# Will this change to a Trainium2 kernel pass its check?

The kernel runs 3 model parts in a row (ditl, mixerb, mamba370) on the 8 cores of one Trainium2 chip. It is written with Tile and Bass and kept as a source tree under src/, which a build step joins into one file. The check builds it, runs it in the instruction-level simulator with the race detector on, and compares the outputs with a reference. The source before the change passes.

## The change

~~~diff
--- a/src/common/mlp.py
+++ b/src/common/mlp.py
@@ -37,7 +37,7 @@
             src = out[:, 0 : len(tiles) * N].rearrange("p (f r t) -> p f r t", f=len(tiles), r=8)
             part, first = parts[tiles[0] // 4], tiles[0] % 4
             dst = part[:, :, first : first + len(tiles), :].rearrange("p r f t -> p f r t")
-            lane = (dve, act)[i % 2]
+            lane = (dve, act)[bank % 2]
             lane.after(ready)
             m_copy = lane.up(nc.vector.tensor_copy(dst, src) if lane is dve else nc.scalar.copy(dst, src))
             sec.free(m_copy, part)
--- a/src/ditl/ffn.py
+++ b/src/ditl/ffn.py
@@ -13,7 +13,7 @@
         _up(prog, sec, half)
 def down(prog, half, step):
     with prog.section(f"ffn_down_{half}{step}") as sec:
-        _down(prog, sec, half, None, DOWN[2 * step : 2 * step + 2])
+        _down(prog, sec, half, None, DOWN[step : step + 1])
 def _up(prog, sec, half):
     sb, h2, hid, root = prog.sb, prog.sb("h2_all_" + half), prog.sb("hid_" + half), prog.sb("root_all_" + half)
     idle.table(prog, "gelu")
--- a/src/ditl/loads.py
+++ b/src/ditl/loads.py
@@ -22,7 +22,7 @@
     parts = [(mod[:, i : i + 1024], w[:, 2048 + i : 3072 + i]) for i in range(0, 4096, 1024)]
     down = ins["ditl_w_down"]
     mats = [matrix(sb(n), ins["ditl_" + n][:, :], run=1024) for n in ("w_o", "w_up")]
-    return [(mod, parts)] + mats + [matrix(sb("w_dn_0"), down[0:256, :])], [matrix(sb("w_dn_1"), down[256:512, :], run=1024)]
+    return [(mod, parts)] + mats + [matrix(sb(f"w_dn_{i}"), down[256 * i : 256 * i + 256, :]) for i in range(2)]
 def sliced(prog):
     sb, ins, pid = prog.sb, prog.ins, prog.rank["pool"]
     own = [(sb("xo")[32 * i : 32 * i + 32, :], ins["ditl_x"][bass.ds(pid * 32 + 256 * i, 32), :]) for i in range(2)]
--- a/src/mamba370/config.py
+++ b/src/mamba370/config.py
@@ -11,6 +11,6 @@
 DT_BIAS, A_LOG, SKIP = 0, 4, 8
 ENTER_BANK, DT_BANK, TALL, RUN = 0, 2, 16, 32
 U_BANKS, GATE_BANK, DECAY_BANKS, CONV_BANKS = (3, 4, 3, 4), 7, (5, 6), (0, 1)
-LINK_BANK, TURN_BANK, MIX_BANKS = 6, 4, (7, 2)
-OUT, SS_BANK, SUM_BANKS = ((0, (0, 1)), (1, (2, 3)), (5, (4, 5)), (3, (6, 7))), 4, (2, 3)
+LINK_BANK, TURN_BANK, MIX_BANKS = 3, 4, (7, 2)
+OUT, SS_BANK, SUM_BANKS = ((0, (0, 1)), (1, (2, 3)), (6, (4, 5)), (5, (6, 7))), 4, (2, 3)
 
--- a/src/mamba370/plan.py
+++ b/src/mamba370/plan.py
@@ -11,8 +11,8 @@
             decay.mask(prog, h)
         idle.keep_warm(prog, sec, GATE_BANK, 5)
         proj.dt(prog, sec)
+        proj.gate(prog, 0)
         m_tall = norm.tall(prog, sec)
-        proj.gate(prog, 0)
         gates = proj.gate(prog, 1)
         softplus = decay.exponent(prog, sec, m_tall)
         m_dt, m_a = decay.dt(prog, softplus)
@@ -33,7 +33,7 @@
         for tile in (VAL, VAL + 1):
             u[tile] = proj.u_tile(prog, tile, ub[tile - 2])
             ub[tile] = proj.scale_u(prog, tile, u[tile])
-        linked = mixing.link(prog, get_put, fades[3])
+        linked = mixing.link(prog, get_put, ub[VAL])
         for tile in (VAL, VAL + 1):
             both = conv.convolve(prog, tile, ub[tile])
         m_sg = conv.silu_gates(prog, gu)
--- a/src/mixerb/fold.py
+++ b/src/mixerb/fold.py
@@ -13,7 +13,7 @@
                 inst = nc.tensor.matmul(shift[:, m : m + 1], w[:, ft, m * 128 : (m + 1) * 128], bias16[:, ft : ft + 1], start=ft == 0, stop=ft == FT - 1)
         dve.after(pe.up(inst))
         if block == 0:
-            idle.keep_warm(prog, sec, WARM_BANK, 3)
+            idle.keep_warm(prog, sec, WARM_BANK, 5)
         for ft in range(FT):
             gain = col[:, G_C[block] + ft : G_C[block] + ft + 1]
             m = dve.up(nc.vector.tensor_scalar(w[:, ft, :], w[:, ft, :], gain, None, ALU.mult))
--- a/src/schedule.py
+++ b/src/schedule.py
@@ -36,14 +36,16 @@
         fold.scale(prog, 0)
         fold.add_up(prog, 0)
         mixer.mix(prog, 0, sb("y0_all_b"))
+        ffn.down(prog, "a", 0)
         mixer_sums.begin(prog, 0, sb("y0_b")[:, 0:6, :])
+        gains.spread(prog, 1)
+        ffn.down(prog, "a", 1)
         mamba_setup.diagonals(prog)
-        gains.spread(prog, 1)
-        ffn.down(prog, "a", 0)
         mixer.add(prog, 0, "x2", sb("x2_own"))
         load_last(prog)
         fold.scale(prog, 1)
-        ffn.down(prog, "a", 1)
+        for step in (2, 3):
+            ffn.down(prog, "a", step)
         fold.add_up(prog, 1)
         exchange.let_pass("x2_all")
         exchange.scatter_parts("part_a")
@@ -64,7 +66,7 @@
         exchange.settle("sp", ["w_in", "w_om", "cd1", "cu1", "td1", "vec_b"])
         mamba.finish(prog)
 def load_ditl(prog):
-    prog.stream.run("loads_ditl", ditl_loads.rest(prog)[0], after=prog.sb("mod_all_a"))
+    prog.stream.run("loads_ditl", ditl_loads.rest(prog), after=prog.sb("mod_all_a"))
 def load_own(prog):
     vec = prog.sb("vec_b")
     prog.read_rank("pool")
@@ -73,7 +75,7 @@
 def load_down(prog):
     vec = prog.sb("vec_b")
     vectors = vector_rows(vec, mixerb_loads.vectors(prog.ins)) + mamba_loads.vectors(prog, vec)
-    loads = ditl_loads.rest(prog)[1] + [(vec, vectors)] + mixerb_loads.rows(prog) + mixerb_loads.block(prog, 0, run=1024)[0:3]
+    loads = [(vec, vectors)] + mixerb_loads.rows(prog) + mixerb_loads.block(prog, 0, run=1024)[0:3]
     prog.stream.run("loads_down", loads, after=prog.sb("h2_all_b"))
 def load_later(prog):
     loads = mixerb_loads.block(prog, 0)[3:] + mamba_loads.heads(prog) + mixerb_loads.block(prog, 1)[0:3]
~~~

## Review

The change touches schedule.py, ditl loads and ffn, mamba370 config and plan, mixerb fold and common mlp. What is the full order of sections and loads in src/schedule.py before the change?

~~~text
$ cat -n src/schedule.py | sed -n '1,80p'
1	from src.common import consts, idle
2	from src.common.loading import vector_rows
3	from src.common.program import Program
4	from src.ditl import ffn, finish, qkv
5	from src.ditl import loads as ditl_loads
6	from src.ditl import plan as ditl
7	from src.mamba370 import loads as mamba_loads
8	from src.mamba370 import plan as mamba
9	from src.mamba370 import setup as mamba_setup
10	from src.mixerb import fold, gains
11	from src.mixerb import loads as mixerb_loads
12	from src.mixerb import plan as mixer
13	from src.mixerb import sums as mixer_sums
14	def run(tc, ins, outs):
15	    prog = Program(tc, ins, outs)
16	    with tc.manual_schedule(), prog.exchange.open() as handle:
17	        prog.exchange.attach(handle)
18	        sb, exchange = prog.sb, prog.exchange
19	        prog.stream.run("loads_vectors", ditl_loads.vectors(prog), "act")
20	        prog.stream.run("loads_first", ditl_loads.first(prog))
21	        consts.first(prog)
22	        qkv.frame(prog)
23	        ditl.modulate(prog)
24	        load_own(prog)
25	        load_ditl(prog)
26	        ditl.begin(prog)
27	        ditl.attend(prog)
28	        ditl.project(prog)
29	        consts.later(prog)
30	        load_down(prog)
31	        ditl.feed_forward(prog)
32	        exchange.let_pass("y0_all_b")
33	        exchange.gather("y0_rest", sb("y0_b")[:, 6:8, :])
34	        load_later(prog)
35	        gains.spread(prog, 0)
36	        fold.scale(prog, 0)
37	        fold.add_up(prog, 0)
38	        mixer.mix(prog, 0, sb("y0_all_b"))
39	        mixer_sums.begin(prog, 0, sb("y0_b")[:, 0:6, :])
40	        mamba_setup.diagonals(prog)
41	        gains.spread(prog, 1)
42	        ffn.down(prog, "a", 0)
43	        mixer.add(prog, 0, "x2", sb("x2_own"))
44	        load_last(prog)
45	        fold.scale(prog, 1)
46	        ffn.down(prog, "a", 1)
47	        fold.add_up(prog, 1)
48	        exchange.let_pass("x2_all")
49	        exchange.scatter_parts("part_a")
50	        mixer.mix(prog, 1, sb("x2_all"))
51	        idle.table(prog, "exp")
52	        mamba_setup.fold_gain(prog)
53	        mixer_sums.begin(prog, 1, sb("x2_own")[:])
54	        finish.finish(prog, "a")
55	        mixer.add(prog, 1, "y1", sb("y1"))
56	        mamba.share_stats(prog)
57	        exchange.let_pass("y1_all")
58	        exchange.gather("y0_a", sb("y0_a"))
59	        mamba_setup.join(prog)
60	        finish.store(prog, "b")
61	        mamba.run(prog)
62	        mixer_sums.store(prog)
63	        finish.store(prog, "a")
64	        exchange.settle("sp", ["w_in", "w_om", "cd1", "cu1", "td1", "vec_b"])
65	        mamba.finish(prog)
66	def load_ditl(prog):
67	    prog.stream.run("loads_ditl", ditl_loads.rest(prog)[0], after=prog.sb("mod_all_a"))
68	def load_own(prog):
69	    vec = prog.sb("vec_b")
70	    prog.read_rank("pool")
71	    loads = ditl_loads.sliced(prog) + [(vec, mamba_loads.own_taps(prog, vec))] + mixerb_loads.own(prog)
72	    prog.stream.run("loads_own", loads, "pool")
73	def load_down(prog):
74	    vec = prog.sb("vec_b")
75	    vectors = vector_rows(vec, mixerb_loads.vectors(prog.ins)) + mamba_loads.vectors(prog, vec)
76	    loads = ditl_loads.rest(prog)[1] + [(vec, vectors)] + mixerb_loads.rows(prog) + mixerb_loads.block(prog, 0, run=1024)[0:3]
77	    prog.stream.run("loads_down", loads, after=prog.sb("h2_all_b"))
78	def load_later(prog):
79	    loads = mixerb_loads.block(prog, 0)[3:] + mamba_loads.heads(prog) + mixerb_loads.block(prog, 1)[0:3]
80	    prog.stream.run("loads_later", loads, after=prog.sb("y0_all_b"))
~~~

src/schedule.py lines 32-65 place ffn.down a 0 after gains.spread 1 and a 1 after fold.scale 1; the change moves them and splits them in four. How do DOWN, step and the down body in src/ditl/ffn.py work, and what does each step write?

~~~text
$ cat -n src/ditl/ffn.py | sed -n '1,80p'
1	from concourse import mybir
2	from src.common import idle
3	from src.common.mlp import down_parts, rows_of, up_gelu
4	from src.common.elementwise import along
5	from src.ditl.config import FT, OWN
6	ALU = mybir.AluOpType
7	UP_BANKS, DOWN = (0, 1, 2, 3), ((4, (0, 1)), (5, (2, 3)), (6, (4, 5)), (7, (6, 7)))
8	def both(prog, half):
9	    with prog.section("ffn_" + half) as sec:
10	        _down(prog, sec, half, _up(prog, sec, half))
11	def up(prog, half):
12	    with prog.section("ffn_up_" + half) as sec:
13	        _up(prog, sec, half)
14	def down(prog, half, step):
15	    with prog.section(f"ffn_down_{half}{step}") as sec:
16	        _down(prog, sec, half, None, DOWN[2 * step : 2 * step + 2])
17	def _up(prog, sec, half):
18	    sb, h2, hid, root = prog.sb, prog.sb("h2_all_" + half), prog.sb("hid_" + half), prog.sb("root_all_" + half)
19	    idle.table(prog, "gelu")
20	    made = up_gelu(prog, sec, sb("w_up2"), [h2[:, :, ft, :] for ft in range(FT)], hid, sb("b_up")[:], UP_BANKS,
21	                   scale=(root[:].rearrange("p r t -> p (r t)"), sb("pre")))
22	    sec.hold(prog.act, hid, sb("b_up"), sb("pre"))
23	    sec.hold(prog.dve, root, sb("pre"))
24	    sec.hold(prog.pe, h2)
25	    return made
26	def _down(prog, sec, half, made, groups=DOWN):
27	    nc, sb, pool = prog.nc, prog.sb, prog.pool
28	    hid, x1 = sb("hid_" + half), sb("x1_" + half)
29	    w = prog.both("w_dn")
30	    down_parts(prog, sec, rows_of(w[0]) + rows_of(w[1]), hid, prog.both("part_" + half), made, groups)
31	    sec.hold(prog.pe, *w)
32	    if groups[-1] == DOWN[-1]:
33	        m = pool.up(nc.gpsimd.tensor_tensor(x1[:], x1[:], along(sb("gated")[:], OWN), ALU.add))
34	        sec.free(m, x1, sb("gated"))
~~~

src/ditl/ffn.py line 7 gives four DOWN groups on banks 4 to 7; line 16 takes two per step, after the change one. Lines 32-34 run the x1 add on the last group. How does down_parts in src/common/mlp.py order copies, banks and frees?

~~~text
$ cat -n src/common/mlp.py | sed -n '1,70p'
1	from concourse import mybir
2	ALU, ACTF = mybir.AluOpType, mybir.ActivationFunctionType
3	N = 256
4	def up_gelu(prog, sec, w, tiles, hid, bias, banks, scale):
5	    nc, pe, dve = prog.nc, prog.pe, prog.dve
6	    outs, done = [prog.banks.f32(banks[m])[:, 0:N] for m in range(hid.shape[1])], []
7	    for m, out in enumerate(outs):
8	        for k, tile in enumerate(tiles):
9	            inst = nc.tensor.matmul(out, w[:, k, m * 128 : (m + 1) * 128], tile, start=k == 0, stop=k == len(tiles) - 1)
10	        done.append(pe.up(inst))
11	    sec.hold(pe, w)
12	    sec.hold(dve, *(prog.banks.pair(pair) for pair in sorted({b // 2 for b in banks})))
13	    return gelu_scaled(prog, outs, done, scale[0], scale[1], hid, bias)
14	def gelu_scaled(prog, outs, done, factor, pre, hid, bias, first=0):
15	    nc, act, dve = prog.nc, prog.act, prog.dve
16	    made = []
17	    for m, out in enumerate(outs, first):
18	        dve.after(done[m - first])
19	        act.after(dve.up(nc.vector.tensor_tensor(pre[:, m, :], out, factor, ALU.mult)))
20	        made.append(act.up(nc.scalar.activation(hid[:, m, :], pre[:, m, :], ACTF.Gelu_apprx_tanh, bias=bias[:, m : m + 1])))
21	    return made
22	def down_parts(prog, sec, w, hid, parts, made, groups, free=(), midway=None):
23	    nc, pe, act, dve = prog.nc, prog.pe, prog.act, prog.dve
24	    last = hid.shape[1] - 1
25	    for m in range(last + 1):
26	        pe.after(made[m] if made else None)
27	        for i, (bank, tiles) in enumerate(groups):
28	            if m == 0 and i < len(free):
29	                pe.after(free[i])
30	            out = prog.banks.f32(bank)
31	            for k, ft in enumerate(tiles):
32	                inst = nc.tensor.matmul(out[:, k * N : (k + 1) * N], w[m][:, ft * 128 : (ft + 1) * 128], hid[:, m, :],
33	                                        start=m == 0 and k == 0, stop=m == last, skip_group_check=True)
34	            if m < last:
35	                continue
36	            ready = pe.up(inst)
37	            src = out[:, 0 : len(tiles) * N].rearrange("p (f r t) -> p f r t", f=len(tiles), r=8)
38	            part, first = parts[tiles[0] // 4], tiles[0] % 4
39	            dst = part[:, :, first : first + len(tiles), :].rearrange("p r f t -> p f r t")
40	            lane = (dve, act)[i % 2]
41	            lane.after(ready)
42	            m_copy = lane.up(nc.vector.tensor_copy(dst, src) if lane is dve else nc.scalar.copy(dst, src))
43	            sec.free(m_copy, part)
44	            sec.hold(lane, prog.banks.pair(bank // 2))
45	            if midway and i == len(groups) // 2 - 1:
46	                midway()
47	    sec.hold(pe, hid)
48	def rows_of(w):
49	    return [w[:, m, :] for m in range(w.shape[1])]
50	def add_up(prog, sec, out, parts, begun=False):
51	    nc, pe, at = prog.nc, prog.pe, 0
52	    for part in parts:
53	        view = part[:].rearrange("p s f t -> p s (f t)")
54	        n = view.shape[2]
55	        for s in range(8):
56	            inst = nc.tensor.matmul(out[:, at : at + n], prog.sb("ident")[:], view[:, s], start=s == 0 and not begun, stop=s == 7, skip_group_check=begun)
57	        at += n
58	        m = pe.up(inst)
59	        sec.free(m, part)
60	    sec.free(m, prog.sb("ident"))
61	    return m
~~~

mlp.py lines 40-44 pick the copying lane, free the part and hold the bank pair. What do free, hold and section do in src/common/lanes.py?

~~~text
$ cat -n src/common/lanes.py | sed -n '1,39p'
1	ENGINES = ("pe", "act", "dve", "pool")
2	class Lane:
3	    def __init__(self, tc, name, engine):
4	        self.name, self.eng, self.n = name, engine, 0
5	        self.sem = tc.alloc_semaphore("lane_" + name)
6	    def up(self, inst):
7	        inst.then_inc(self.sem, 1)
8	        self.n += 1
9	        return (self, self.n)
10	    def after(self, *marks):
11	        for m in marks:
12	            if m is not None:
13	                self.eng.wait_ge(m[0].sem, m[1])
14	class Section:
15	    def __init__(self, prog, name):
16	        self.prog, self.name, self.done, self.held = prog, name, {}, []
17	    def __enter__(self):
18	        for lane in self.prog.lanes:
19	            lane.n = 0
20	        self.guard = self.prog.tc.tile_critical(name=self.name, done=self.done)
21	        self.guard.__enter__()
22	        return self
23	    def free(self, mark, *tensors):
24	        self.done.setdefault((mark[0].sem, mark[1]), []).extend(t[:] for t in tensors)
25	    def hold(self, lane, *tensors):
26	        self.held.append((lane, tensors))
27	    def loaded(self, sem, count, *tensors):
28	        self.done.setdefault((sem, count), []).extend(t[:] for t in tensors)
29	    def __exit__(self, kind, value, trace):
30	        if kind is None:
31	            for lane, tensors in [h for h in self.held if h[0].n]:
32	                self.free((lane, lane.n), *tensors)
33	            for lane in self.prog.lanes:
34	                if lane.n:
35	                    self.done.setdefault((lane.sem, lane.n), [])
36	        return self.guard.__exit__(kind, value, trace)
37	def make_lanes(tc):
38	    nc = tc.nc
39	    return [Lane(tc, n, e) for n, e in zip(ENGINES, (nc.tensor, nc.scalar, nc.vector, nc.gpsimd))]
~~~

The mamba part changes the order of gate and tall, the anchor of link, and bank numbers. What is the full order in src/mamba370/plan.py?

~~~text
$ cat -n src/mamba370/plan.py | sed -n '1,62p'
1	from src.common import idle
2	from src.mamba370 import conv, decay, mixing, norm, out, proj
3	from src.mamba370.config import DECAY_BANKS, GATE_BANK, GET, HEADS, PUT, VAL
4	def share_stats(prog):
5	    norm.stats(prog)
6	    prog.exchange.gather("rms", prog.sb("rms_mine"))
7	def run(prog):
8	    sb, act, dve = prog.sb, prog.act, prog.dve
9	    with prog.section("mamba") as sec:
10	        for h in (0, 1):
11	            decay.mask(prog, h)
12	        idle.keep_warm(prog, sec, GATE_BANK, 5)
13	        proj.dt(prog, sec)
14	        m_tall = norm.tall(prog, sec)
15	        proj.gate(prog, 0)
16	        gates = proj.gate(prog, 1)
17	        softplus = decay.exponent(prog, sec, m_tall)
18	        m_dt, m_a = decay.dt(prog, softplus)
19	        u = {GET: proj.u_tile(prog, GET)}
20	        m_neg = decay.runs(prog, sec, m_a)
21	        spread = [decay.spread(prog, sec, h) for h in (0, 1)]
22	        fades = [decay.fade(prog, 0, spread[0], m_neg), decay.fade(prog, 1, spread[1])]
23	        gu = proj.scale_gates(prog, gates)
24	        ub = {GET: proj.scale_u(prog, GET, u[GET])}
25	        u[PUT] = proj.u_tile(prog, PUT)
26	        ub[PUT] = proj.scale_u(prog, PUT, u[PUT])
27	        for h, tile in ((2, GET), (3, PUT)):
28	            decay.mask(prog, h, fades[h - 2])
29	            fades.append(decay.fade(prog, h, decay.spread(prog, sec, h)))
30	            both = conv.convolve(prog, tile, ub[tile])
31	        idle.table(prog, "silu")
32	        get_put = conv.silu(prog, GET, both)
33	        for tile in (VAL, VAL + 1):
34	            u[tile] = proj.u_tile(prog, tile, ub[tile - 2])
35	            ub[tile] = proj.scale_u(prog, tile, u[tile])
36	        linked = mixing.link(prog, get_put, fades[3])
37	        for tile in (VAL, VAL + 1):
38	            both = conv.convolve(prog, tile, ub[tile])
39	        m_sg = conv.silu_gates(prog, gu)
40	        values = conv.silu(prog, VAL, both)
41	        turned = mixing.turn_values(prog, values)
42	        mixing.skips(prog, gu, m_neg)
43	        idle.keep_warm(prog, sec, DECAY_BANKS[0], 2)
44	        lf = [mixing.weights(prog, h, linked, fades[h]) for h in range(HEADS)]
45	        m_vdt = mixing.values(prog, turned, m_dt)
46	        mixed = [mixing.heads(prog, i, lf[2 * i + 1], m_vdt) for i in range(2)]
47	        gated, squares = zip(*(mixing.gate(prog, i, mixed[i], m_sg) for i in range(2)))
48	        idle.keep_warm(prog, sec, DECAY_BANKS[0], 1)
49	        out.parts(prog, sec, gated, squares)
50	        idle.table(prog, "exp")
51	        work = [sb(n) for n in ("ub", "gu", "uc", "sg", "dt_pre", "dt_low", "dt", "a", "rate", "neg_run",
52	                                "fade", "lf", "vdt", "m2", "sqm", "diag", "ident", "rms_all")]
53	        for lane in prog.lanes:
54	            sec.hold(lane, *work)
55	        for lane in (act, dve):
56	            sec.hold(lane, *prog.banks.pairs)
57	    prog.exchange.scatter_parts("partu")
58	def finish(prog):
59	    out.finish(prog)
60	    for half in ("_0", "_1"):
61	        prog.exchange.gather("y2" + half, prog.sb("y2_row" + half))
62	    out.store(prog)
~~~

LINK_BANK moves from 6 to 3 in the change. What does src/mamba370/mixing.py write to and read from LINK_BANK, and which waits stand around it?

~~~text
$ cat -n src/mamba370/mixing.py | sed -n '1,51p'
1	from concourse import mybir
2	from src.common.elementwise import along
3	from src.mamba370.config import GET, HEADS, LINK_BANK, MIX_BANKS, PUT, T, TURN_BANK, VAL
4	ALU, ACTF = mybir.AluOpType, mybir.ActivationFunctionType
5	def link(prog, *ready):
6	    nc, sb, pe = prog.nc, prog.sb, prog.pe
7	    uc, out = sb("uc"), prog.banks.f32(LINK_BANK)
8	    pe.after(*ready)
9	    nc.tensor.matmul(out[:, 0:T], uc[:, PUT, 0:128], uc[:, GET, :], start=True, stop=True)
10	    return pe.up(nc.tensor.matmul(out[:, T : T + 128], uc[:, PUT, 128:256], uc[:, GET, 128:256], start=True, stop=True))
11	def turn_values(prog, *ready):
12	    nc, sb, pe = prog.nc, prog.sb, prog.pe
13	    uc, bank = sb("uc"), prog.banks.b16(TURN_BANK)
14	    pe.after(*ready)
15	    for j in range(2):
16	        for i in range(2):
17	            inst = nc.tensor.transpose(bank[:, j * 256 + i * 128 : j * 256 + (i + 1) * 128], uc[:, VAL + i, j * 128 : (j + 1) * 128], sb("ident")[:])
18	    return pe.up(inst)
19	def values(prog, *ready):
20	    nc, sb, dve = prog.nc, prog.sb, prog.dve
21	    dve.after(*ready)
22	    for j in range(2):
23	        src = prog.banks.b16(TURN_BANK)[:, j * 256 : (j + 1) * 256].rearrange("p (h e) -> p h e", h=HEADS)
24	        dst = sb("vdt")[:, j, :].rearrange("p (h e) -> p h e", h=HEADS)
25	        m = dve.up(nc.vector.tensor_tensor(dst, src, along(sb("dt")[:, j, :], 64), ALU.mult))
26	    return m
27	def weights(prog, head, *ready):
28	    nc, sb, dve = prog.nc, prog.sb, prog.dve
29	    dve.after(*ready)
30	    return dve.up(nc.vector.tensor_tensor(sb("lf")[:, head, :], sb("fade")[:, head, :], prog.banks.f32(LINK_BANK)[:, 0:384], ALU.mult))
31	def skips(prog, *free):
32	    nc, sb = prog.nc, prog.sb
33	    prog.pe.after(*free)
34	    for i in range(2):
35	        nc.tensor.matmul(prog.banks.f32(MIX_BANKS[i])[:, 0:T], sb("diag")[:, 16 + i, :], sb("uc")[:, VAL + i, :], start=True, stop=True)
36	def heads(prog, i, *ready):
37	    nc, sb, pe = prog.nc, prog.sb, prog.pe
38	    out, vdt, lf = prog.banks.f32(MIX_BANKS[i]), sb("vdt"), sb("lf")
39	    pe.after(*ready)
40	    for h in (2 * i, 2 * i + 1):
41	        rows = slice(64 * (h % 2), 64 * (h % 2) + 64)
42	        nc.tensor.matmul(out[rows, 0:T], vdt[:, 0, h * 64 : (h + 1) * 64], lf[:, h, 0:T], start=False, stop=False, skip_group_check=True)
43	        inst = nc.tensor.matmul(out[rows, 128:T], vdt[:, 1, h * 64 : (h + 1) * 64], lf[:, h, T:384], start=False, stop=True, skip_group_check=True)
44	    return pe.up(inst)
45	def gate(prog, i, *ready):
46	    nc, sb, act, dve = prog.nc, prog.sb, prog.act, prog.dve
47	    m2 = sb("m2")
48	    dve.after(*ready)
49	    m = dve.up(nc.vector.tensor_tensor(m2[:, i, :], prog.banks.f32(MIX_BANKS[i])[:, 0:T], sb("sg")[:, i, :], ALU.mult))
50	    act.after(m)
51	    return m, act.up(nc.scalar.activation(sb("sqm")[:, i, :], m2[:, i, :], ACTF.Square))
~~~

mixing.py lines 9-10 write LINK_BANK on PE and line 30 reads it on DVE; plan.py line 36 waits get_put and fades 3, after the change get_put and ub of VAL. What does src/mamba370/proj.py do with U_BANKS, GATE_BANK and marks?

~~~text
$ cat -n src/mamba370/proj.py | sed -n '1,33p'
1	from concourse import mybir
2	from src.common.elementwise import across
3	from src.mamba370.config import DT_BANK, GATE_BANK, HEADS, KT, T, U_BANKS, W_DT, W_GATE, W_U
4	from src.mamba370.norm import root
5	ALU = mybir.AluOpType
6	def dt(prog, sec):
7	    nc, sb, pe = prog.nc, prog.sb, prog.pe
8	    y, w, out = sb("y1_all"), sb("w_in"), prog.banks.f32(DT_BANK)
9	    for j in range(2):
10	        for q in range(4):
11	            for ft in range(KT):
12	                nc.tensor.matmul(out[32 * q : 32 * q + 32, j * HEADS : (j + 1) * HEADS], y[:, 4 * j + q, ft, :], w[:, ft, W_DT : W_DT + HEADS],
13	                                 start=ft == 0, stop=ft == KT - 1)
14	    sec.hold(pe, y, w)
15	def channels(prog, out, first):
16	    nc, pe, y, w = prog.nc, prog.pe, prog.sb("y1_all"), prog.sb("w_in")
17	    for ft in range(KT):
18	        inst = nc.tensor.matmul(out, w[:, ft, first : first + 128], y[:, :, ft, :], start=ft == 0, stop=ft == KT - 1)
19	    return pe.up(inst)
20	def u_tile(prog, tile, *free):
21	    prog.pe.after(*free)
22	    return channels(prog, prog.banks.f32(U_BANKS[tile])[:, 0:T], W_U[tile])
23	def gate(prog, i):
24	    return channels(prog, prog.banks.f32(GATE_BANK)[:, i * T : (i + 1) * T], W_GATE + 128 * i)
25	def scale_u(prog, tile, ready):
26	    nc, sb, dve = prog.nc, prog.sb, prog.dve
27	    dve.after(ready)
28	    return dve.up(nc.vector.tensor_tensor(sb("ub")[:, tile, 3 : 3 + T], prog.banks.f32(U_BANKS[tile])[:, 0:T], root(prog), ALU.mult))
29	def scale_gates(prog, ready):
30	    nc, sb, dve = prog.nc, prog.sb, prog.dve
31	    dve.after(ready)
32	    src = prog.banks.f32(GATE_BANK)[:, 0 : 2 * T].rearrange("p (i t) -> p i t", i=2)
33	    return dve.up(nc.vector.tensor_tensor(sb("gu")[:], src, across(root(prog), 2), ALU.mult))
~~~

Which banks does src/mamba370/decay.py write and read, and on which engine do dt, exponent, runs, spread and fade stand?

~~~text
$ cat -n src/mamba370/decay.py | sed -n '1,53p'
1	from concourse import mybir
2	from src.mamba370.config import DECAY_BANKS, DT_BANK, DT_BIAS, HEADS, RUN, TALL
3	ALU, ACTF = mybir.AluOpType, mybir.ActivationFunctionType
4	def exponent(prog, sec, ready):
5	    nc, sb, act, dve = prog.nc, prog.sb, prog.act, prog.dve
6	    pre, low, src, heads = sb("dt_pre"), sb("dt_low"), prog.banks.f32(DT_BANK), sb("heads")
7	    dve.after(ready)
8	    for j in range(2):
9	        m = dve.up(nc.vector.scalar_tensor_tensor(pre[:, j, :], src[:, j * HEADS : (j + 1) * HEADS], src[:, TALL + j : TALL + j + 1],
10	                                                  heads[:, DT_BIAS : DT_BIAS + HEADS], ALU.mult, ALU.add))
11	    dve.after(m)
12	    dve.after(dve.up(nc.vector.tensor_scalar(low[:], pre[:], -1.0, None, ALU.mult)))
13	    act.after(dve.up(nc.vector.tensor_tensor(low[:], low[:], pre[:], ALU.min)))
14	    act.after(act.up(nc.scalar.activation(low[:], low[:], ACTF.Exp)))
15	    sec.hold(dve, heads)
16	    return act.up(nc.scalar.activation(low[:], low[:], ACTF.Ln, bias=1.0))
17	def dt(prog, softplus):
18	    nc, sb, dve = prog.nc, prog.sb, prog.dve
19	    dts = sb("dt")
20	    dve.after(softplus)
21	    m_dt = dve.up(nc.vector.scalar_tensor_tensor(dts[:], sb("dt_pre")[:], 0.0, sb("dt_low")[:], ALU.max, ALU.add))
22	    dve.after(m_dt)
23	    return m_dt, dve.up(nc.vector.scalar_tensor_tensor(sb("a")[:], dts[:], -1.0, sb("rate")[:].unsqueeze(1).to_broadcast([128, 2, HEADS]), ALU.mult, ALU.mult))
24	def runs(prog, sec, ready):
25	    nc, sb, pe, dve = prog.nc, prog.sb, prog.pe, prog.dve
26	    out = prog.banks.f32(DT_BANK)[:, RUN : RUN + 2 * HEADS]
27	    pe.after(ready)
28	    m = pe.up(nc.tensor.matmul(out, sb("steps")[:, 0:128], sb("a")[:].rearrange("p j h -> p (j h)"), start=True, stop=True))
29	    sec.hold(pe, sb("a"), sb("steps"))
30	    dve.after(m)
31	    return dve.up(nc.vector.tensor_scalar(sb("neg_run")[:].rearrange("p j h -> p (j h)"), out, -1.0, None, ALU.mult))
32	def mask(prog, head, *bank_free):
33	    nc, sb = prog.nc, prog.sb
34	    prog.pe.after(*bank_free)
35	    out = prog.banks.f32(DECAY_BANKS[head % 2]).rearrange("p (b c) -> p b c", b=2)[:, :, 0:128]
36	    nc.tensor.matmul(out, sb("ident")[:], sb("mask")[:].unsqueeze(1).to_broadcast([128, 2, 128]), start=True, stop=False, skip_group_check=True)
37	def spread(prog, sec, head, *ready):
38	    nc, sb, pe = prog.nc, prog.sb, prog.pe
39	    a, step, out = sb("a"), sb("steps"), prog.banks.f32(DECAY_BANKS[head % 2])
40	    summand = lambda j: a[:, j, head : head + 1].to_broadcast([128, 128])
41	    pe.after(*ready)
42	    nc.tensor.matmul(out[:, 0:256], summand(0), step[:, 0:256], start=False, stop=False, skip_group_check=True)
43	    inst = nc.tensor.matmul(out[:, 128:384].rearrange("p (b t) -> p b t", b=2), summand(1), step[:, 0:128].unsqueeze(1).to_broadcast([128, 2, 128]),
44	                            start=False, stop=True, skip_group_check=True)
45	    sec.hold(pe, sb("mask"), sb("ident"))
46	    return pe.up(inst)
47	def fade(prog, head, *ready):
48	    nc, sb, act = prog.nc, prog.sb, prog.act
49	    src, out, neg = prog.banks.f32(DECAY_BANKS[head % 2]), sb("fade"), sb("neg_run")
50	    act.after(*ready)
51	    for j, cols in enumerate((slice(0, 256), slice(256, 384))):
52	        m = act.up(nc.scalar.activation(out[:, head, cols], src[:, cols], ACTF.Exp, bias=neg[:, j, head : head + 1]))
53	    return m
~~~

Which banks and waits does src/mamba370/conv.py use?

~~~text
$ cat -n src/mamba370/conv.py | sed -n '1,19p'
1	from concourse import mybir
2	from src.mamba370.config import CONV_BANKS, T
3	ACTF = mybir.ActivationFunctionType
4	def convolve(prog, tile, ready):
5	    nc, sb, pe = prog.nc, prog.sb, prog.pe
6	    out = prog.banks.f32(CONV_BANKS[tile // 2])[:, tile % 2 * T : (tile % 2 + 1) * T]
7	    pe.after(ready)
8	    for tap in range(4):
9	        inst = nc.tensor.matmul(out, sb("diag")[:, 4 * tile + tap, :], sb("ub")[:, tile, tap : tap + T], start=tap == 0, stop=tap == 3)
10	    return pe.up(inst)
11	def silu(prog, first, ready):
12	    nc, act = prog.nc, prog.act
13	    act.after(ready)
14	    dst = prog.sb("uc")[:, first : first + 2, :].rearrange("p i t -> p (i t)")
15	    return act.up(nc.scalar.activation(dst, prog.banks.f32(CONV_BANKS[first // 2]), ACTF.Silu))
16	def silu_gates(prog, ready):
17	    nc, sb, act = prog.nc, prog.sb, prog.act
18	    act.after(ready)
19	    return act.up(nc.scalar.activation(sb("sg")[:].rearrange("p i t -> p (i t)"), sb("gu")[:].rearrange("p i t -> p (i t)"), ACTF.Silu))
~~~

scale_u of VAL is the read of bank 3 that ub of VAL marks, and get_put is an ACT mark after the fades, which read banks 5 and 6 on ACT. Which banks does src/mixerb/sums.py hold across an accumulation begun in mixer_sums.begin and finished in mixer.add with an ffn step between?

~~~text
$ cat -n src/mixerb/sums.py | sed -n '1,37p'
1	from concourse import mybir
2	from src.common import idle
3	from src.common.elementwise import along
4	from src.common.mlp import add_up
5	from src.common.store import rows_out, turn_rows
6	from src.mixerb.config import B_DN, FT, OWN, ROW_BANKS, SUM_BANK, WARM_BANK
7	ALU = mybir.AluOpType
8	def begin(prog, block, x):
9	    nc, sb, pe = prog.nc, prog.sb, prog.pe
10	    u, td, bias = sb("u"), sb("td_own"), sb("b_td_own")
11	    tiled = prog.banks.f32(SUM_BANK)[:, 0 : FT * OWN].rearrange("p (f t) -> p f t", f=FT)
12	    with prog.section(f"residual{block}") as sec:
13	        nc.tensor.matmul(tiled, sb("ident")[:], x, start=True, stop=False, skip_group_check=True)
14	        nc.tensor.matmul(tiled, sb("ones_row")[0:1, 0:128], bias[:, block, :].unsqueeze(1).to_broadcast([1, FT, OWN]), start=False, stop=False, skip_group_check=True)
15	        for ft in range(FT):
16	            for m in range(3):
17	                inst = nc.tensor.matmul(tiled[:, ft, :], u[:, m, ft * 128 : (ft + 1) * 128], td[:, block, m, :], start=False, stop=False, skip_group_check=True)
18	        m = pe.up(inst)
19	        sec.free(m, u, td, bias, sb("ones_row"), sb("ident"), sb("x2_own") if block else sb("y0_b"), prog.banks.pair(SUM_BANK // 2))
20	def add(prog, block, out):
21	    nc, sb, dve = prog.nc, prog.sb, prog.dve
22	    bank = prog.banks.f32(SUM_BANK)[:, 0 : FT * OWN]
23	    with prog.section(f"sum{block}") as sec:
24	        if block:
25	            idle.keep_warm(prog, sec, WARM_BANK, 2)
26	        m = add_up(prog, sec, bank, prog.both("partm_all"), begun=True)
27	        if block:
28	            idle.keep_warm(prog, sec, WARM_BANK, 2)
29	        dve.after(m)
30	        m = dve.up(nc.vector.tensor_tensor(out[:], bank.rearrange("p (f t) -> p f t", f=FT), along(sb("col_b")[:, B_DN[block] : B_DN[block] + FT], OWN), ALU.add))
31	        sec.free(m, out)
32	        sec.hold(dve, prog.banks.pair(SUM_BANK // 2), sb("col_b"))
33	def store(prog):
34	    rows = prog.sb("y1_rows")
35	    with prog.section("y1_rows") as sec:
36	        turn_rows(prog, sec, [prog.sb("y1_all")], rows, ROW_BANKS, (prog.act, prog.dve))
37	    rows_out(prog, prog.outs[1], 0, rows)
~~~

gains.spread 1 now stands between ffn steps 0 and 1. Which tiles and banks does src/mixerb/gains.py use?

~~~text
$ cat -n src/mixerb/gains.py | sed -n '1,14p'
1	from src.mixerb.config import HALF
2	PAIRS = (0, 3)
3	def spread(prog, block):
4	    nc, sb, pe, act = prog.nc, prog.sb, prog.pe, prog.act
5	    rows = sb("rows_t")
6	    with prog.section(f"gains{block}") as sec:
7	        for i, name in enumerate("gb"):
8	            wide, tile = prog.banks.wide(PAIRS[i], HALF), sb(f"{name}_t{block}")
9	            for n in range(2):
10	                inst = nc.tensor.matmul(wide[:, n, :], sb("ones_row")[0:1, 0:128], rows[:, 2 * block + i, n * HALF : (n + 1) * HALF], start=True, stop=True)
11	            m = pe.up(inst)
12	            act.after(m)
13	            sec.free(act.up(nc.scalar.copy(tile[:].rearrange("p (n f) -> p n f", n=2), wide)), tile, prog.banks.pair(PAIRS[i]))
14	        sec.free(m, rows, sb("ones_row"))
~~~

Spread writes pairs 0 and 3, and residual0 leaves SUM_BANK accumulating. SUM_BANK lives from residual0 to sum0, and of the reordered steps step 1 runs in between. Which number has SUM_BANK in src/mixerb/config.py, and which banks has the mixer?

~~~text
$ cat -n src/mixerb/config.py | sed -n '1,13p'
1	EPS = 1e-6
2	FT = 6
3	OWN = 32
4	HALF = 384
5	D = FT * 128
6	G_C, B_C, B_UP, B_DN, B_TU = (0, 12), (6, 18), (24, 27), (30, 36), (42, 45)
7	MEAN, VAR, RSTD = 12, 13, 14
8	ROW_BANKS = (6, 7)
9	X1_BANKS = ((6, (0, 1), True), (7, (2, 3), False), (0, (4,), True), (1, (5,), False))
10	UP_BANKS, STAT_BANK, SUM_BANK = (2, 3, 4), 5, 2
11	DOWN = ((6, (0, 1)), (7, (2, 3)), (0, (4,)), (1, (5,)))
12	FOLD_BANKS, WARM_BANK = (0, 2), 1
13	STEP = 132
~~~

SUM_BANK is bank 2, clear of ffn banks 4 to 7 and spread pairs 0 and 3. Tile's semaphore handling stays unread. Does the changed kernel pass the check?

## Verdict

1. The change moves LINK_BANK to 3 and OUT to 0, 1, 6, 5, moves gate 0 before tall, splits ffn.down in four, and loads w_dn_1 earlier.
2. Bank 3: U tile VAL is read by scale_u (proj.py 28); link now waits for that mark. The link scores are read by weights on DVE; OUT no longer writes bank 3.
3. Banks 5 and 6: fade reads them on ACT. get_put is a later ACT mark (plan.py 29-32), so the dropped fades[3] wait is covered before keep_warm and OUT.
4. Lanes: OUT and mixer DOWN (6, 7, 0, 1) keep DVE, ACT alternation. Each ffn step has one lane, which frees its part and holds its pair (mlp.py 43-44).
5. The sum begun in bank 2 (sums.py 13) stays open until sum0; ffn steps 0 and 1 use 4 and 5, spread uses pairs 0 and 3. Steps 2 and 3 use 6 and 7 as their own sections; the x1 add runs in step 3 alone.
6. The extra warm matmuls write bank 1.
7. The heaviest risk is item 3, and it is closed. Tile's handling of semaphores between sections was not read and stays open, likely harmless.

Forecast: passes.

## The check

~~~text
tile_stack_ditl_mixerb_mamba370.py: 49 modules, 1925 lines
Relative error of output 0 in the simulator: 2.399e-03
Relative error of output 1 in the simulator: 4.899e-03
Relative error of output 2 in the simulator: 6.423e-03
1 passed
~~~

## What the pass rests on

The kernel passed, with relative errors 2.399e-03, 4.899e-03 and 6.423e-03. Bank 3 now holds U tile VAL and then the link scores, and line 36 of src/mamba370/plan.py passes ub[VAL] as the mark between them. Does the race detector report bank 3 once that mark is taken away and get_put is kept?

mixing.link writes PSUM bank 3 on PE, while proj.scale_u of tile VAL reads U tile VAL from the same bank on DVE. The mark ub[VAL] is the wait that puts the read first. get_put is an ACT mark of the silu over tiles GET and PUT, and the u_tile call of VAL + 1 waits for ub[PUT], an earlier DVE mark; neither follows the read of VAL. Without ub[VAL] the first link matmul should be reported as a write against the DVE read in pair1.

~~~diff
--- a/src/mamba370/plan.py
+++ b/src/mamba370/plan.py
@@ -33,7 +33,7 @@
         for tile in (VAL, VAL + 1):
             u[tile] = proj.u_tile(prog, tile, ub[tile - 2])
             ub[tile] = proj.scale_u(prog, tile, u[tile])
-        linked = mixing.link(prog, get_put, ub[VAL])
+        linked = mixing.link(prog, get_put)
         for tile in (VAL, VAL + 1):
             both = conv.convolve(prog, tile, ub[tile])
         m_sg = conv.silu_gates(prog, gu)
~~~

Data race: the build should succeed and the race detector should raise RaceCondition on pair1, between the PE matmul of mixing.py line 9 and the DVE tensor_tensor of proj.py line 28.

~~~text
tile_stack_ditl_mixerb_mamba370.py: 49 modules, 1925 lines
E   concourse.bass_interp.WorkerRaceCondition: Worker process crashed during simulation: 1 (exit code 1), 2 (exit code 1), 3 (exit code 1), 4 (exit code 1), 5 (exit code 1), 6 (exit code 1), 7 (exit code 1), 8 (exit code 1)
E   Worker 1 raised bass_rust.PsumBankConflict: PSUM bank conflict (core 0): PE WRITE(pair1) and the earlier DVE READ(pair1) both use PSUM bank 3, partitions 0-31, and nothing orders them: the earlier instruction is DVE instruction #192 and engine PE is only synchronized with DVE instructions through #191. Two engines may not access one 2048-byte PSUM bank within the same 32-partition quadrant at the same time, reads included and whether or not their bytes overlap (here partitions 0-127 on DVE and 0-127 on PE): the bank is one single-ported RAM per partition and the hardware does not arbitrate. On trn2 the NEFF runs to completion and NRT reports TRAINIUM_NC_ERROR_TYPE_PSUM_COLLISION (NRT_EXEC_COMPLETED_WITH_ERR, code 1004), a colliding read can return corrupted data and a colliding Activation or DVE write is mostly dropped; measured for every pairing of a PE write, an Activation read or write and a DVE read or write in one block, clean across quadrants and across banks. Order the two with a semaphore wait, or put them on different banks. (neuron-cc's scheduler fences such pairs, in a
E   Prior Instruction I-2599 : DVE TensorTensor wait:S[lane_pe]>=145 out=[dt.bfloat16@timed_kernel/ub_183_set+523:[[1040, 128], [1, 256]]] in=[dt.float32@pair1_set+512:[[1024, 128], [1, 256]], dt.float32@timed_kernel/rms_all_250_set:[[256, 128], [1, 256]]] op=AluOpType.mult  update:S[lane_dve]++1 layer=timed_kernel
E   Current Instruction I-2610 :  PE Matmult wait:S[lane_act]>=109 out=[dt.float32@pair1_set+512:[[1024, 128], [1, 256]]] in=[dt.bfloat16@timed_kernel/uc_216_set:[[1024, 128], [1, 256]], dt.bfloat16@timed_kernel/uc_216_set+256:[[1024, 128], [1, 128]]] start_tensor_calc=True stop_tensor_calc=True tile_size=(128, 128) tile_position=(0, 0)  layer=timed_kernel
E   Prior READ AP: PhysicalAccessPattern(ap=[[1024, 128], [1, 256]], offset=512, dtype=dt.float32, dynamic_ap_info=None, memref='pair1', memsetref='pair1_set', shape_register=None, bass_ap=None)
E   Current WRITE AP: PhysicalAccessPattern(ap=[[1024, 128], [1, 256]], offset=512, dtype=dt.float32, dynamic_ap_info=None, memref='pair1', memsetref='pair1_set', shape_register=None, bass_ap=None)
E   Prior Instruction Traceback:
E     File "test_sim_stack_ditl_mixerb_mamba370.py", line 1161, in test_tile_stack_ditl_mixerb_mamba370
E       _rtest()
E     File "test_sim_stack_ditl_mixerb_mamba370.py", line 867, in test_tile_stack_ditl_mixerb_mamba370
E       _ret = tile_stack_ditl_mixerb_mamba370_kernel(tc, ins, outs)
E     File "src/main.py:8, in tile_stack_ditl_mixerb_mamba370_kernel
E       schedule__run(tc, ins, outs)
E     File "src/schedule.py:63, in schedule__run
E       mamba370_plan__run(prog)
E     File "src/mamba370/plan.py:35, in mamba370_plan__run
E       ub[tile] = mamba370_proj__scale_u(prog, tile, u[tile])
E     File "src/mamba370/proj.py:28, in mamba370_proj__scale_u
E       return dve.up(nc.vector.tensor_tensor(sb("ub")[:, tile, 3 : 3 + mamba370_config__T], prog.banks.f32(mamba370_config__U_BANKS[tile])[:, 0:mamba370_config__T], mamba370_norm__root(prog), mamba370_proj__ALU.mult))
E   Current Instruction Traceback:
E     File "test_sim_stack_ditl_mixerb_mamba370.py", line 1161, in test_tile_stack_ditl_mixerb_mamba370
E       _rtest()
E     File "test_sim_stack_ditl_mixerb_mamba370.py", line 867, in test_tile_stack_ditl_mixerb_mamba370
E       _ret = tile_stack_ditl_mixerb_mamba370_kernel(tc, ins, outs)
E     File "src/main.py:8, in tile_stack_ditl_mixerb_mamba370_kernel
E       schedule__run(tc, ins, outs)
E     File "src/schedule.py:63, in schedule__run
E       mamba370_plan__run(prog)
E     File "src/mamba370/plan.py:36, in mamba370_plan__run
E       linked = mamba370_mixing__link(prog, get_put)
E     File "src/mamba370/mixing.py:9, in mamba370_mixing__link
E       nc.tensor.matmul(out[:, 0:mamba370_config__T], uc[:, mamba370_config__PUT, 0:128], uc[:, mamba370_config__GET, :], start=True, stop=True)
E   (The other workers' errors are in this exception's `raised`, and on stderr.)
1 failed
~~~

## Why

In src/mamba370/plan.py the change gives mixing.link the mark ub[VAL] in place of fades[3], while src/mamba370/config.py moves LINK_BANK from 6 to 3. Bank 3, in pair1, also holds U tile VAL, which scale_u reads on DVE (src/mamba370/proj.py line 28) before link's PE matmul overwrites it (src/mamba370/mixing.py line 9). With that mark the kernel passed; without it, worker 1 raised PsumBankConflict on these two accesses, PE being synchronized with DVE through #191 while the read is #192. The runs do not isolate the other edits.

In both versions that passed, link waited for a mark covering the other engine's last read of its bank, fades[3] for bank 6 and ub[VAL] for bank 3, and the try that kept get_put alone failed.

Read before the verdict: src/schedule.py:1-80, src/ditl/ffn.py:1-80, src/common/mlp.py:1-70, src/common/lanes.py:1-39, src/mamba370/plan.py:1-62, src/mamba370/mixing.py:1-51, src/mamba370/proj.py:1-33, src/mamba370/decay.py:1-53, src/mamba370/conv.py:1-19, src/mixerb/sums.py:1-37, src/mixerb/gains.py:1-14, src/mixerb/config.py:1-13.
